# Will this change to a Trainium2 kernel pass its check?

The kernel runs 3 model parts in a row (fnetb, mingru, cerebras) on the 8 cores of one Trainium2 chip. It is written with Tile and Bass and kept as a source tree under src/, which a build step joins into one file. The check builds it, runs it in the instruction-level simulator with the race detector on, and compares the outputs with a reference. The source before the change passes.

## The change

~~~diff
--- a/src/cerebras/dense.py
+++ b/src/cerebras/dense.py
@@ -29,7 +29,7 @@
 def down(core):
     c, mem, out = core, core.mem, core.bank[0][:, 0:192]
     w = c.stream.use(*(f"cd{k}" for k in range(6)))
-    wait(c.PE, *c.late.now)
+    wait(c.PE, *c.last.now)
     c.PE.matmul(out, lhsT=mem["ones"][:], rhs=mem["end_bias"][:], start=True, stop=False)
     for n, (first, last) in enumerate(PARTS):
         wait(c.PE, *c.links.hidden[n].now)
--- a/src/cerebras/heads.py
+++ b/src/cerebras/heads.py
@@ -32,7 +32,7 @@
 def value(core):
     c, mem, out = core, core.mem, ring.take(core, 4)[0:64, 0:384]
     w = c.stream.use(*(f"cv{k}" for k in range(3)))
-    wait(c.PE, *c.late.now)
+    wait(c.PE, *c.last.now)
     c.PE.matmul(out, lhsT=mem["ones"][:, 0:64], rhs=mem["v_bias"][:], start=True, stop=False)
     for k in range(12):
         ins = c.PE.matmul(out, lhsT=mem["h_t"][:, k, :], rhs=w[k // 4][:, k % 4, :], start=False, stop=k == 11)
--- a/src/common/core.py
+++ b/src/common/core.py
@@ -9,16 +9,16 @@
         nc = tc.nc
         self.PE, self.ACT, self.DVE, self.POOL, self.SP = nc.tensor, nc.scalar, nc.vector, nc.gpsimd, nc.sync
         self.pe, self.act, self.dve, self.pool = (Tick(tc, n) for n in ("pe", "act", "dve", "pool"))
-        self.first, self.early, self.small, self.late = (Tick(tc, n) for n in ("first", "early", "small", "late"))
+        self.first, self.early, self.small, self.last = (Tick(tc, n) for n in ("first", "early", "small", "last"))
         self.table = [Tick(tc, f"table{i}") for i in range(7)]
         self.mem = Arena(nc)
         self.bank = self.mem.banks
         self.columns = Columns(self)
         self.stream = Stream(self)
         self.links = Links(self)
-        self.listed = [self.pe, self.act, self.dve, self.pool, self.first, self.early, self.small, self.late]
+        self.listed = [self.pe, self.act, self.dve, self.pool, self.first, self.early, self.small, self.last]
         self.listed += self.table + self.stream.ticks
-        self.together = [self.first, self.early, self.small, self.late, *self.table]
+        self.together = [self.first, self.early, self.small, self.last, *self.table]
         self.free = {}
         self.marks = {}
         self.evacuated = [[] for _ in range(8)]
--- /dev/null
+++ b/src/common/held.py
@@ -0,0 +1,15 @@
+def held(eng, value, most):
+    reg = eng.alloc_register()
+    eng.reg_mov(reg, value)
+    return eng.snap(reg, donate=True).with_bounds(min_val=0, max_val=most)
+class Places:
+    def __init__(self, eng, rank):
+        half = rank % 2
+        self.first = {n: held(eng, half * n, n) for n in (6, 12)}
+        self.second = {n: held(eng, (1 - half) * n, n) for n in (6, 12)}
+        self.entering = held(eng, half * 24 + rank // 2, 27)
+class Late:
+    def __init__(self, eng, rank):
+        late = (rank + 6) // 8
+        self.count, self.column = held(eng, late * 16, 16), held(eng, late * 128, 128)
+
--- a/src/mingru/carry.py
+++ b/src/mingru/carry.py
@@ -2,9 +2,8 @@
 from src.common.tick import wait
 A = mybir.AluOpType
 def in_order(core, tile, width):
-    half = core.rank % 2
-    flat = tile[:].rearrange("p s c -> p (s c)")
-    return flat[:, bass.ds(half * width, width)], flat[:, bass.ds((1 - half) * width, width)]
+    flat, places = tile[:].rearrange("p s c -> p (s c)"), core.places
+    return flat[:, bass.ds(places.first[width], width)], flat[:, bass.ds(places.second[width], width)]
 def join(core, v):
     c, V, step = core, core.DVE, core.mem["step"]
     first, second = in_order(c, c.mem["last"], 12)
@@ -24,20 +23,20 @@
     c.DVE.memset(mem["joined"][:], 0.0)
     c.cleared = c.dve.by(c.DVE.memset(mem["steps_t"][:, 0, :], 0.0))
     wait(c.POOL, c.dve, v)
-    c.links.gather(c.links.ends, mem["steps_t"][:, 1, :], mem["step_t"][:], pattern="R p f -> S (R p) f")
+    c.links.gather(c.links.ends, mem["steps_t"][:, 1, :], mem["step_t"][:], False, "R p f -> S (R p) f")
     c.holds(c.pe, *c.names("step", "ident32"), bank)
     c.holds(c.dve, mem["step_t"])
     c.holds(c.pool, mem["step_t"])
 def receive(core):
     c, mem, bank = core, core.mem, core.bank[0]
-    late = (c.rank + 6) // 8
-    wait(c.DVE, c.dve, c.cleared)
-    c.DVE.wait_ge(c.links.ends.sem, late * 16)
-    steps = mem["steps_t"][:].rearrange("p s f -> p (s f)")[:, bass.ds(late * 128, 128)]
-    wait(c.PE, c.dve, c.dve.by(c.DVE.tensor_copy(mem["picked"][:], steps)))
+    wait(c.POOL, c.dve, c.cleared)
+    c.POOL.wait_ge(c.links.ends.sem, c.late.count)
+    steps = mem["steps_t"][:].rearrange("p s f -> p (s f)")[:, bass.ds(c.late.column, 128)]
+    wait(c.PE, c.pool, c.pool.by(c.POOL.tensor_copy(mem["picked"][:], steps)))
     v = c.pe.by(c.PE.transpose(bank[:, 0:96], mem["picked"][:], mem["ident32"][0:96, 0:96]))
     c.holds(c.pe, mem["picked"], mem["ident32"], bank)
-    c.holds(c.dve, mem["steps_t"], mem["picked"])
+    c.holds(c.pool, mem["steps_t"], mem["picked"])
+    c.holds(c.dve, mem["steps_t"])
     return v
 def combine(core, received):
     c, V, out, joined = core, core.DVE, core.mem["carries"], core.mem["joined"]
@@ -49,7 +48,7 @@
     wait(V, c.dve, v)
     v = c.dve.by(V.tensor_tensor_scan(out[:], joined[:, 1, :], joined[:, 0, :], 0.0, op0=A.mult, op1=A.add))
     wait(V, c.dve, v)
-    entering = out[:, bass.ds(c.rank % 2 * 24 + c.rank // 2, 6, step=4)]
+    entering = out[:, bass.ds(c.places.entering, 6, step=4)]
     first, second = in_order(c, c.mem["carry"], 6)
     ends, _ = in_order(c, c.mem["last"], 12)
     V.tensor_copy(first, entering)
--- a/src/mingru/out.py
+++ b/src/mingru/out.py
@@ -8,7 +8,7 @@
     if s == 0:
         terms.append((mem["ident"][:], lambda h: mem["keep"][:, 384 * h : 384 * h + 384], None))
         if bias:
-            terms.append((mem["ones"][:], lambda h: mem[bias][:, 384 * h : 384 * h + 384], c.late.now))
+            terms.append((mem["ones"][:], lambda h: mem[bias][:, 384 * h : 384 * h + 384], c.last.now))
     counts = sums.product(c, s, terms)
     c.holds(c.pe, mem["hidden"])
     if s == 0:
--- a/src/mingru/trail.py
+++ b/src/mingru/trail.py
@@ -1,22 +1,27 @@
 from concourse import mybir
 from src.common.tick import wait
 A = mybir.AluOpType
+POOLED = 4
 def prepare(core, sided):
-    c, mem, V = core, core.mem, core.DVE
-    wait(V, c.act, sided)
-    for f in range(6):
-        for name in ("product", "state"):
-            t = mem[name][:, f, :]
-            v = c.dve.by(V.tensor_tensor(t, t, mem["side"][:, f, :], op=A.mult))
-    c.holds(c.dve, *c.names("product", "state", "side"))
-    return v
+    c, mem, counts = core, core.mem, []
+    for eng, tick, chunks in ((c.DVE, c.dve, range(POOLED)), (c.POOL, c.pool, range(POOLED, 6))):
+        wait(eng, c.act, sided)
+        for f in chunks:
+            for name in ("product", "state"):
+                t = mem[name][:, f, :]
+                ins = eng.tensor_tensor(t, t, mem["side"][:, f, :], op=A.mult)
+        counts.append(tick.by(ins))
+        c.holds(tick, *c.names("product", "state", "side"))
+    return counts
 def trail(core, carried, prepared):
     c, mem, V = core, core.mem, core.DVE
-    wait(V, c.dve, max(carried, prepared))
+    wait(V, c.dve, max(carried, prepared[0]))
     counts = {}
     for s in (1, 0):
         at = slice(128 * s, 128 * s + 128)
         for f in range(6):
+            if f == POOLED:
+                wait(V, c.pool, prepared[1])
             ins = V.scalar_tensor_tensor(mem["hidden"][:, f, at], mem["product"][:, f, at], mem["carry"][:, s, f : f + 1], mem["state"][:, f, at], op0=A.mult, op1=A.add)
             counts[s, f] = c.dve.by(ins)
     c.holds(c.dve, *c.names("product", "state", "carry", "hidden"))
--- a/src/plan.py
+++ b/src/plan.py
@@ -19,7 +19,7 @@
     first = (("gain_row", "fnetb_g_b0"), ("bias_row", "fnetb_b_b0"), ("down_bias", "fnetb_b_m0down"))
     last = (("out_bias", "mingru_b_o"), ("v_bias", "cerebras_b_v"), ("o_bias", "cerebras_b_o"), ("end_bias", "cerebras_b_down"))
     early_rows = core.columns.loads(0) + [lambda v=v: consts.put(core, core.early, *v) for v in first]
-    small = core.columns.loads(1) + [lambda v=v: consts.put(core, core.late, *v) for v in last]
+    small = core.columns.loads(1) + [lambda v=v: consts.put(core, core.last, *v) for v in last]
     tables, up, down, gates, sides = fnetb.tables(ins), fnetb.up(ins), fnetb.down(ins), mingru.gates(ins), mingru.sides(ins)
     gated, gated_down, heads, dense = mingru.up(ins), mingru.down(ins), cerebras.heads(ins), cerebras.dense(ins)
     first, y, o = [*up, *down, *keys(0, 2), *gates[:1]], sides[:3], sides[3:]
--- a/src/schedule.py
+++ b/src/schedule.py
@@ -6,6 +6,7 @@
 from src.common.arena import BF
 from src.common.core import Core
 from src.common.flip import flip
+from src.common.held import Late, Places
 from src.common.ready import preload, spare, warm
 from src.common.tick import wait, waits
 from src.fnetb import angles, columns, config as fnetb, down, finish, tables, tokens, up
@@ -17,7 +18,7 @@
     plan.stream(c)
     c.turned, c.keys, c.pairs, c.scanned = [], Keys(c), 0, [0, 0]
     c.parts = [[c.nc.dram_tensor(f"gather{i}{n}", [256, 768], BF) for n in range(4)] for i in (0, 1)]
-    c.last = c.nc.dram_tensor("gather2", [128, 1536], BF)
+    c.third = c.nc.dram_tensor("gather2", [128, 1536], BF)
     with c.section("all layers"):
         fnet_layer(c)
         gates_part(c)
@@ -25,7 +26,7 @@
         attention(c, hand_over(c))
         dense_part(c)
     stores = [(outs[i][256 * n : 256 * n + 256, :], part[:, :]) for i, parts in enumerate(c.parts) for n, part in enumerate(parts)]
-    for some in (stores[:1], stores[1:7], stores[7:], [(outs[2][:, :], c.last[:, :])]):
+    for some in (stores[:1], stores[1:7], stores[7:], [(outs[2][:, :], c.third[:, :])]):
         store(c, some)
 def store(c, pairs):
     for arm in c.tc.SwitchCoreId([mybir.EngineType.SP], n=128):
@@ -41,7 +42,8 @@
     tables.load(c)
     c.stream.pump()
     consts.build(c)
-    c.rank = c.DVE.partition_id()
+    c.places = Places(c.DVE, c.DVE.partition_id())
+    c.late = Late(c.POOL, c.POOL.partition_id())
     warm(c, 36)
     c.links.greet(c.table[1].now)
     spare(c)
@@ -103,8 +105,10 @@
     carry.exchange(c, joined)
     c.stream.pump()
     prepared = trail.prepare(c, sided)
-    c.keys.flip("aaaaaaaaaa")
-    counts = trail.trail(c, carry.combine(c, carry.receive(c)), prepared)
+    c.keys.flip("aaaaaa")
+    received = carry.receive(c)
+    c.keys.flip("aaaa")
+    counts = trail.trail(c, carry.combine(c, received), prepared)
     warm(c, 10)
     c.stream.pump()
     product = lambda s: out.product(c, s, "go", 6, lambda f: (c.dve, counts[s, f]), "out_bias")
@@ -126,6 +130,7 @@
 def hand_over(c):
     summed = sums.receive(c, 3)
     a, d = sums.copy(c, 0, c.mem["keep"], [n for _, n in summed])
+    wait(c.POOL, *c.links.cast.now)
     wait(c.POOL, c.act, a)
     wait(c.POOL, c.dve, d)
     keep = c.mem["keep"]
@@ -177,5 +182,5 @@
     dense.up(c, ready)
     c.holds(c.pool, c.parts[1][3])
     warm(c, 24)
-    last.finish(c, dense.down(c), c.last)
+    last.finish(c, dense.down(c), c.third)
 
~~~

## Review

The change moves the carry pick from DVE to POOL, keeps offsets in registers, splits the trail preparation and renames two attributes. This first look asks where src/schedule.py sets c.rank and c.last.

~~~text
$ cat -n src/schedule.py | sed -n '1,80p'
1	from concourse import mybir
2	from src import plan
3	from src.cerebras import config as cerebras, dense, finish as last, heads, intake, mix, out as output, prepare, scores, weights, widen
4	from src.cerebras.keys import BANKS, Keys
5	from src.common import consts, norm, sums
6	from src.common.arena import BF
7	from src.common.core import Core
8	from src.common.flip import flip
9	from src.common.ready import preload, spare, warm
10	from src.common.tick import wait, waits
11	from src.fnetb import angles, columns, config as fnetb, down, finish, tables, tokens, up
12	from src.mingru import carry, config as mingru, gates, out, scan, sides, trail, up as gated
13	F = mybir.ActivationFunctionType
14	def run(tc, ins, outs):
15	    c = Core(tc, ins, outs)
16	    plan.place(c)
17	    plan.stream(c)
18	    c.turned, c.keys, c.pairs, c.scanned = [], Keys(c), 0, [0, 0]
19	    c.parts = [[c.nc.dram_tensor(f"gather{i}{n}", [256, 768], BF) for n in range(4)] for i in (0, 1)]
20	    c.last = c.nc.dram_tensor("gather2", [128, 1536], BF)
21	    with c.section("all layers"):
22	        fnet_layer(c)
23	        gates_part(c)
24	        gated_part(c)
25	        attention(c, hand_over(c))
26	        dense_part(c)
27	    stores = [(outs[i][256 * n : 256 * n + 256, :], part[:, :]) for i, parts in enumerate(c.parts) for n, part in enumerate(parts)]
28	    for some in (stores[:1], stores[1:7], stores[7:], [(outs[2][:, :], c.last[:, :])]):
29	        store(c, some)
30	def store(c, pairs):
31	    for arm in c.tc.SwitchCoreId([mybir.EngineType.SP], n=128):
32	        if arm.logical % 8 == 0:
33	            for out, source in pairs:
34	                c.SP.dma_start(out=out, in_=source, max_dma_last_dim=1536)
35	def send_rows(c, i):
36	    v = c.links.to_root(i, lambda r: c.parts[i][r // 2][128 * (r % 2) : 128 * (r % 2) + 128, :], c.mem["keep"][:])
37	    c.rows_sent = (c.pool, v)
38	    c.holds(c.pool, c.mem["keep"], *c.parts[i])
39	def fnet_layer(c):
40	    consts.load(c)
41	    tables.load(c)
42	    c.stream.pump()
43	    consts.build(c)
44	    c.rank = c.DVE.partition_id()
45	    warm(c, 36)
46	    c.links.greet(c.table[1].now)
47	    spare(c)
48	    angles.turn(c, 0)
49	    angles.turn(c, 1)
50	    for k in range(8):
51	        if k + 2 < 8:
52	            angles.turn(c, k + 2)
53	        tokens.add(c, k)
54	    ready = tokens.evacuate(c)
55	    sums.send(c, 0, columns.product(c, 1, ready))
56	    columns.product(c, 0, ready)
57	    c.columns.build(0)
58	    preload(c, F.Gelu_apprx_tanh)
59	    summed = sums.receive(c, 0)
60	    c.stream.pump()
61	    xt = c.mem["xt0"]
62	    ready = turn_over(c, 0, summed, fnetb.EPS, True, xt, fnetb.GAIN, fnetb.BIAS, idle=16)
63	    hid = up.up(c, xt, ready, lambda: (tables.spread_rows(c), prepare.build(c)))
64	    c.stream.pump()
65	    sums.send(c, 1, down.product(c, 1, xt, hid[1]))
66	    c.columns.build(1)
67	    gates.biases(c)
68	    down.product(c, 0, xt, hid[0])
69	def turn_over(c, e, ready, eps, centred, xt, gain, bias=None, keep=None, idle=0):
70	    pieces = norm.halves(c)
71	    v = norm.stats(c, pieces, eps, centred, ready, keep)
72	    warm(c, idle)
73	    if centred:
74	        d, a = norm.scale(c, pieces, centred, v)
75	        flipped = flip(c, xt, [(c.dve, d), (c.act, a)], c.mem["rows"], c.mem["ident"], gain, bias)
76	    else:
77	        flipped = flip(c, xt, [(c.dve, norm.diagonal(c, v)), (c.act, c.kept)], keep, c.mem["diag"], gain)
78	    warm(c, 12)
79	    return sums.share(c, e, xt, flipped)
80	def gates_part(c):
~~~

Lines 1 to 68 show c.rank set by c.DVE.partition_id at line 44 and c.last as a DRAM tensor at line 20. This look asks what stands around the carry exchange and hand_over in the rest of the file.

~~~text
$ cat -n src/schedule.py | sed -n '80,159p'
80	def gates_part(c):
81	    mem = c.mem
82	    summed = sums.receive(c, 1)
83	    c.stream.pump()
84	    c.keys.flip("aaaa")
85	    v = norm.stats(c, norm.halves(c), fnetb.EPS, True, summed)
86	    kept = finish.rows(c, v)
87	    c.keys.flip("aaaa")
88	    v = finish.mean_square(c, kept, mingru.EPS)
89	    c.keys.flip("a")
90	    warm(c, 28)
91	    flipped = flip(c, mem["xt1"], [(c.dve, norm.diagonal(c, v))], mem["keep"], mem["diag"], mingru.GAIN)
92	    c.keys.flip("dd")
93	    ready = sums.share(c, 1, mem["xt1"], flipped)
94	    send_rows(c, 0)
95	    c.holds(c.dve, mem["keep"])
96	    c.holds(c.act, mem["keep"])
97	    preload(c, F.Sigmoid)
98	    gates.forget_and_feed(c, mem["xt1"], 0, ready[0])
99	    begun = sides.begin(c, mem["xt1"])
100	    gates.forget_and_feed(c, mem["xt1"], 1, ready[1])
101	    joined = carry.join(c, scan.ends(c))
102	    sided = sides.end(c, mem["xt1"], begun)
103	    carry.exchange(c, joined)
104	    c.stream.pump()
105	    prepared = trail.prepare(c, sided)
106	    c.keys.flip("aaaaaaaaaa")
107	    counts = trail.trail(c, carry.combine(c, carry.receive(c)), prepared)
108	    warm(c, 10)
109	    c.stream.pump()
110	    product = lambda s: out.product(c, s, "go", 6, lambda f: (c.dve, counts[s, f]), "out_bias")
111	    sums.send(c, 2, product(1))
112	    product(0)
113	def gated_part(c):
114	    mem = c.mem
115	    c.keys.flip("adadadada")
116	    summed = sums.receive(c, 2)
117	    c.stream.pump()
118	    wait(c.ACT, *c.rows_sent)
119	    ready = turn_over(c, 2, summed, mingru.EPS, False, mem["xt0"], mingru.MLP_GAIN, keep=mem["keep"], idle=24)
120	    counts = gated.up(c, mem["xt0"], ready)
121	    c.stream.pump()
122	    product = lambda s: out.product(c, s, "md", 8, lambda f: (c.dve, counts[f // 2, s]))
123	    sums.send(c, 3, product(1))
124	    product(0)
125	    c.keys.flip("adadad")
126	def hand_over(c):
127	    summed = sums.receive(c, 3)
128	    a, d = sums.copy(c, 0, c.mem["keep"], [n for _, n in summed])
129	    wait(c.POOL, c.act, a)
130	    wait(c.POOL, c.dve, d)
131	    keep = c.mem["keep"]
132	    c.stream.pump()
133	    of = lambda t, r: t[64 * (r % 2) : 64 * (r % 2) + 64]
134	    c.links.fan_out(c.links.rows, c.mem["row_in"][:], lambda r: of(keep[:], r))
135	    counted = norm.stats(c, [keep[:, 0:384], keep[:, 384:768]], cerebras.EPS, True, [(c.act, a), (c.dve, d)])
136	    wait(c.POOL, c.dve, counted)
137	    stat = c.mem["stat"][:, 0:4]
138	    v = c.links.fan_out(c.links.stats, c.mem["stat_in"][:, 0:4], lambda r: of(stat, r), (c.links.rows, c.links.stats))
139	    c.sliced = c.links.fan_out(c.links.slices, c.mem["x_slice"][:], lambda r: keep[:, 192 * (r % 4) : 192 * (r % 4) + 192], (c.links.slices,))
140	    c.holds(c.pool, *c.names("keep", "row_in", "x_slice", "stat", "stat_in"))
141	    c.holds(c.dve, keep)
142	    return v
143	def attention(c, arrived):
144	    mem = c.mem
145	    send_rows(c, 1)
146	    c.stream.pump()
147	    c.keys.flip("aaaaaaadadad")
148	    assert c.keys.n == BANKS
149	    c.stream.pump()
150	    normalized = intake.normalize(c, arrived)
151	    warm(c, 24)
152	    ready = intake.flip(c, normalized)
153	    warm(c, 12)
154	    q, k = heads.query_and_key(c, ready)
155	    preload(c, F.Exp)
156	    multiplied = scores.multiply(c, q, k)
157	    scored = scores.cached(c, c.keys, q)
158	    new = scores.new(c, multiplied)
159	    c.stream.pump()
~~~

The renames turn the tick late into last and hand c.late to a new class. This look asks which lines of src use late, last or rank as an attribute, and whether one keeps an old name.

~~~text
$ grep -rnE '\.(late|last|rank|third|places|entering|cast|listed|together)\b' src
src/schedule.py:20:    c.last = c.nc.dram_tensor("gather2", [128, 1536], BF)
src/schedule.py:28:    for some in (stores[:1], stores[1:7], stores[7:], [(outs[2][:, :], c.last[:, :])]):
src/schedule.py:44:    c.rank = c.DVE.partition_id()
src/schedule.py:180:    last.finish(c, dense.down(c), c.last)
src/common/core.py:12:        self.first, self.early, self.small, self.late = (Tick(tc, n) for n in ("first", "early", "small", "late"))
src/common/core.py:19:        self.listed = [self.pe, self.act, self.dve, self.pool, self.first, self.early, self.small, self.late]
src/common/core.py:20:        self.listed += self.table + self.stream.ticks
src/common/core.py:21:        self.together = [self.first, self.early, self.small, self.late, *self.table]
src/common/core.py:39:        for t in c.listed:
src/common/core.py:47:            n = tick.n if tick in c.together else n
src/common/core.py:49:        for t in c.listed:
src/common/exchange.py:20:        self.sent, self.lent, self.cast, self.read = (tick(n) for n in ("sent", "lent", "cast", "read"))
src/common/exchange.py:39:        G.remote_dma_broadcast_einops(theirs, mine, arrived.sem, self.cast.sem, repeat=pattern)
src/common/exchange.py:40:        self.cast.arrives(G.remote_dma_broadcast_local_sem_inc)
src/common/exchange.py:43:            wait(G, *self.cast.now)
src/plan.py:22:    small = core.columns.loads(1) + [lambda v=v: consts.put(core, core.late, *v) for v in last]
src/mingru/out.py:11:            terms.append((mem["ones"][:], lambda h: mem[bias][:, 384 * h : 384 * h + 384], c.late.now))
src/mingru/carry.py:5:    half = core.rank % 2
src/mingru/carry.py:33:    late = (c.rank + 6) // 8
src/mingru/carry.py:52:    entering = out[:, bass.ds(c.rank % 2 * 24 + c.rank // 2, 6, step=4)]
src/cerebras/dense.py:32:    wait(c.PE, *c.late.now)
src/cerebras/heads.py:35:    wait(c.PE, *c.late.now)
~~~

The carry exchange is one place where the change moves work between engines. This look asks what src/mingru/carry.py waits for and holds in the version before the change.

~~~text
$ cat -n src/mingru/carry.py | sed -n '1,70p'
1	from concourse import bass, mybir
2	from src.common.tick import wait
3	A = mybir.AluOpType
4	def in_order(core, tile, width):
5	    half = core.rank % 2
6	    flat = tile[:].rearrange("p s c -> p (s c)")
7	    return flat[:, bass.ds(half * width, width)], flat[:, bass.ds((1 - half) * width, width)]
8	def join(core, v):
9	    c, V, step = core, core.DVE, core.mem["step"]
10	    first, second = in_order(c, c.mem["last"], 12)
11	    two = lambda ap: ap.rearrange("p (k f) -> p k f", k=2)
12	    wait(V, c.dve, v)
13	    v = c.dve.by(V.tensor_tensor(two(step[:]), two(first), second[:, 6:12].unsqueeze(1).broadcast_to([128, 2, 6]), op=A.mult))
14	    wait(V, c.dve, v)
15	    v = c.dve.by(V.tensor_tensor(step[:, 0:6], step[:, 0:6], second[:, 0:6], op=A.add))
16	    c.holds(c.dve, step, c.mem["last"])
17	    return v
18	def exchange(core, v):
19	    c, mem, bank = core, core.mem, core.bank[0]
20	    wait(c.PE, c.dve, v)
21	    w = c.pe.by(c.PE.transpose(bank[0:12, 0:128], mem["step"][:], mem["ident32"][:]))
22	    wait(c.DVE, c.pe, w)
23	    v = c.dve.by(c.DVE.tensor_copy(mem["step_t"][:], bank[0:12, 0:128]))
24	    c.DVE.memset(mem["joined"][:], 0.0)
25	    c.cleared = c.dve.by(c.DVE.memset(mem["steps_t"][:, 0, :], 0.0))
26	    wait(c.POOL, c.dve, v)
27	    c.links.gather(c.links.ends, mem["steps_t"][:, 1, :], mem["step_t"][:], pattern="R p f -> S (R p) f")
28	    c.holds(c.pe, *c.names("step", "ident32"), bank)
29	    c.holds(c.dve, mem["step_t"])
30	    c.holds(c.pool, mem["step_t"])
31	def receive(core):
32	    c, mem, bank = core, core.mem, core.bank[0]
33	    late = (c.rank + 6) // 8
34	    wait(c.DVE, c.dve, c.cleared)
35	    c.DVE.wait_ge(c.links.ends.sem, late * 16)
36	    steps = mem["steps_t"][:].rearrange("p s f -> p (s f)")[:, bass.ds(late * 128, 128)]
37	    wait(c.PE, c.dve, c.dve.by(c.DVE.tensor_copy(mem["picked"][:], steps)))
38	    v = c.pe.by(c.PE.transpose(bank[:, 0:96], mem["picked"][:], mem["ident32"][0:96, 0:96]))
39	    c.holds(c.pe, mem["picked"], mem["ident32"], bank)
40	    c.holds(c.dve, mem["steps_t"], mem["picked"])
41	    return v
42	def combine(core, received):
43	    c, V, out, joined = core, core.DVE, core.mem["carries"], core.mem["joined"]
44	    steps = c.bank[0][:, 0:72].rearrange("p (g h k) -> p h k g", g=3, h=2)
45	    wait(V, c.pe, received)
46	    for k in (0, 1):
47	        to = joined[:, k, :].rearrange("p (h f g) -> p h f g", h=2, g=4)[:, :, :, 1:4]
48	        v = c.dve.by(V.tensor_copy(to, steps[:, :, 6 * k : 6 * k + 6]))
49	    wait(V, c.dve, v)
50	    v = c.dve.by(V.tensor_tensor_scan(out[:], joined[:, 1, :], joined[:, 0, :], 0.0, op0=A.mult, op1=A.add))
51	    wait(V, c.dve, v)
52	    entering = out[:, bass.ds(c.rank % 2 * 24 + c.rank // 2, 6, step=4)]
53	    first, second = in_order(c, c.mem["carry"], 6)
54	    ends, _ = in_order(c, c.mem["last"], 12)
55	    V.tensor_copy(first, entering)
56	    v = c.dve.by(V.tensor_tensor(second, entering, ends[:, 6:12], op=A.mult))
57	    wait(V, c.dve, v)
58	    v = c.dve.by(V.tensor_tensor(second, second, ends[:, 0:6], op=A.add))
59	    c.holds(c.dve, out, joined, *c.names("carry", "last"), c.bank[0])
60	    return v
~~~

The grep shows ten uses that the diff renames: core.py 12, 19, 21, plan.py 22, out.py 11, dense.py 32, heads.py 35, schedule.py 20, 28, 180. The renames leave no old use on these lines. Open hazards: cast wait dropped, step_t reuse, POOL blocked on ends, registers, product and state halves, picked. What do gather's flag and the cast tick do?

~~~text
$ cat -n src/common/exchange.py | sed -n '1,80p'
1	from concourse.libnrt import PhysicalAddress
2	from concourse.replica_groups import get_dma_mask_from_physical, logical_to_physical_core_id
3	from src.common.tick import Tick, wait
4	ARMS = 128
5	def route(arm, rank):
6	    there = PhysicalAddress.from_phys(logical_to_physical_core_id(arm.logical - arm.logical % 8 + rank))
7	    return dict(pid=there.pnc, routing_id=there.rid, dma_engine_mask=get_dma_mask_from_physical(arm.pa.phys, there.phys))
8	def engines(to):
9	    return bin(to["dma_engine_mask"]).count("1")
10	def share_out(arm, rank):
11	    to, narrow = route(arm, rank), min(route(arm, r)["dma_engine_mask"] for r in range(8))
12	    if to["dma_engine_mask"] != narrow:
13	        to["dma_engine_mask"] &= ~narrow
14	    assert engines(to) == 8, to
15	    return to
16	class Links:
17	    def __init__(self, core):
18	        tick = lambda name: Tick(core.tc, name, fresh=True)
19	        self.core = core
20	        self.sent, self.lent, self.cast, self.read = (tick(n) for n in ("sent", "lent", "cast", "read"))
21	        self.pair, self.shared = ([tick(f"{n}{e}") for e in range(4)] for n in ("pair", "shared"))
22	        self.ends, self.mix, self.x = (tick(n) for n in ("ends_in", "mix_in", "x_in"))
23	        self.hidden = [tick(f"hidden_in{n}") for n in range(4)]
24	        self.rows, self.stats, self.slices = (tick(n) for n in ("rows_in", "stats_in", "slices_in"))
25	        self.calm = tick("calm")
26	        self.hello = tick("hello")
27	        self.root = [tick(f"root{i}") for i in range(3)]
28	        self.reads = dict.fromkeys(range(8), 0)
29	        self.waited = dict.fromkeys(range(8), 0)
30	    def to_pair(self, arrived, read, theirs, mine):
31	        c = self.core
32	        for arm in c.POOL.switch_core_id(n=ARMS):
33	            c.POOL.remote_dma(theirs, mine, arrived.sem, read.sem, **route(arm, arm.logical % 8 ^ 1))
34	        arrived.arrives(16)
35	        read.arrives(16)
36	        return c.pool.by(c.POOL.nop())
37	    def gather(self, arrived, theirs, mine, settle=True, pattern="R p f -> S p R f"):
38	        c, G = self.core, self.core.POOL
39	        G.remote_dma_broadcast_einops(theirs, mine, arrived.sem, self.cast.sem, repeat=pattern)
40	        self.cast.arrives(G.remote_dma_broadcast_local_sem_inc)
41	        arrived.arrives(16)
42	        if settle:
43	            wait(G, *self.cast.now)
44	        c.pool.by(G.nop())
45	    def arms(self, send, landed=None):
46	        c, after = self.core, dict(self.reads)
47	        for arm in c.POOL.switch_core_id(n=ARMS):
48	            rank = arm.logical % 8
49	            after[rank] = self.reads[rank] + send(arm, rank)
50	            if landed:
51	                if after[rank] > self.waited[rank]:
52	                    c.POOL.wait_ge(self.read.sem, after[rank])
53	                landed(rank)
54	        self.reads = after
55	        if landed:
56	            self.waited = dict(after)
57	        return c.pool.by(c.POOL.nop())
58	    def transfer(self, arm, rank, arrived, theirs, mine, by=route):
59	        to = by(arm, rank)
60	        self.core.POOL.remote_dma(theirs, mine, arrived.sem, self.read.sem, **to)
61	        return engines(to)
62	    def fan_out(self, arrived, theirs, mine, await_=()):
63	        G, transfer = self.core.POOL, self.transfer
64	        def send(arm, rank):
65	            return sum(transfer(arm, r, arrived, theirs, mine(r), share_out) for r in range(8)) if rank == 0 else 0
66	        def landed(rank):
67	            for tick in await_:
68	                G.wait_ge(tick.sem, 8)
69	        return self.arms(send, landed if await_ else None)
70	    def calm_down(self):
71	        self.arms(lambda arm, rank: 0, lambda rank: self.core.POOL.nop().then_inc(self.calm.sem, 1) if rank else None)
72	    def to_root(self, i, theirs, mine):
73	        G, arrived = self.core.POOL, self.root[i]
74	        send = lambda arm, rank: self.transfer(arm, 0, arrived, theirs(rank), mine)
75	        return self.arms(send, lambda rank: G.wait_ge(arrived.sem, 96) if rank == 0 else None)
76	    def greet(self, after):
77	        c, t = self.core, self.core.mem["hello"]
78	        v = c.dve.by(c.DVE.memset(t[:, 0:8], 0.0))
79	        wait(c.POOL, c.dve, v)
80	        wait(c.POOL, *after)
~~~

Exchange.py lines 39 to 44 show that settle=False drops the POOL wait on cast, so POOL reaches the nop of line 44 without waiting for cast. This look asks which rows give a region and an offset, and so which tiles share bytes with step_t, steps_t and picked.

~~~text
$ grep -rnE '"(act|ring|const|keys|values)", [0-9]|"(act|ring)",|step_t|steps_t|picked' src
src/common/core.py:11:        self.pe, self.act, self.dve, self.pool = (Tick(tc, n) for n in ("pe", "act", "dve", "pool"))
src/common/stream.py:76:        load.tensor = c.mem.place(load.name, "ring", load.at % UNITS * UNIT, load.shape)
src/common/shared.py:3:    "xt0": ("act", 0, (128, 2, 6, 128), BF), "xt1": ("act", 3072, (128, 2, 6, 128), BF), "hidden": ("act", 6144, (128, 12, 256), BF),
src/common/shared.py:4:    "send": ("act", 12288, (128, 768), BF), "rows": ("act", 13824, (128, 768), BF), "keep": ("act", 15360, (128, 768), BF),
src/common/shared.py:5:    **{f"recv{e}": ("act", 16896 + 1536 * e, (128, 768), BF) for e in range(4)},
src/common/shared.py:6:    "stat": ("act", 39424, (128, 8), F32), "raw": ("act", 39456, (128, 12), F32), "spare": ("act", 39520, (128, 8), F32),
src/common/shared.py:7:    "square_sums": ("act", 39552, (128, 2), F32), "diag": ("act", 13824, (128, 128), BF),
src/common/consts.py:5:    "ident32": ("const", 0, (128, 128), F32), "ident": ("const", 512, (128, 128), BF), "ones": ("const", 1984, (1, 128), BF), "hello": ("const", 2240, (16, 16), BF),
src/common/columns.py:6:PLAN = {"cols": ("const", 1024, (128, 112), F32), "vecs0": ("const", 1472, (24, 128), BF), "vecs1": ("const", 1728, (84, 128), BF)}
src/fnetb/plan.py:4:    "cos_t": ("values", 0, (128, 2, 1024), BF), "sin_t": ("values", 4096, (128, 2, 1024), BF), "x_cols": ("values", 8192, (128, 8, 384), BF),
src/fnetb/plan.py:5:    "angles": ("values", 14336, (128, 8, 512), BF), "x_rows": ("values", LATER, (128, 768), BF), "mixed": ("values", LATER + 3072, (128, 3, 512), BF),
src/fnetb/plan.py:7:    "wide": ("values", LATER + 9216, (128, 768), F32), "gain_row": ("act", 23040, (1, 768), BF), "bias_row": ("act", 24576, (1, 768), BF),
src/fnetb/plan.py:8:    "down_bias": ("const", 2304, (1, 768), BF),
src/mingru/plan.py:10:    "step_t": ("act", 35680, (12, 128), F32), "steps_t": ("act", 31584, (96, 2, 128), F32), "picked": ("act", 32608, (96, 128), F32), "opened": ("act", 3072, (128, 2, 256), BF),
src/mingru/plan.py:11:    "forget_bias": ("const", 5376, (128, 12), F32), "out_bias": ("const", 3840, (1, 768), BF),
src/mingru/carry.py:23:    v = c.dve.by(c.DVE.tensor_copy(mem["step_t"][:], bank[0:12, 0:128]))
src/mingru/carry.py:25:    c.cleared = c.dve.by(c.DVE.memset(mem["steps_t"][:, 0, :], 0.0))
src/mingru/carry.py:27:    c.links.gather(c.links.ends, mem["steps_t"][:, 1, :], mem["step_t"][:], pattern="R p f -> S (R p) f")
src/mingru/carry.py:29:    c.holds(c.dve, mem["step_t"])
src/mingru/carry.py:30:    c.holds(c.pool, mem["step_t"])
src/mingru/carry.py:36:    steps = mem["steps_t"][:].rearrange("p s f -> p (s f)")[:, bass.ds(late * 128, 128)]
src/mingru/carry.py:37:    wait(c.PE, c.dve, c.dve.by(c.DVE.tensor_copy(mem["picked"][:], steps)))
src/mingru/carry.py:38:    v = c.pe.by(c.PE.transpose(bank[:, 0:96], mem["picked"][:], mem["ident32"][0:96, 0:96]))
src/mingru/carry.py:39:    c.holds(c.pe, mem["picked"], mem["ident32"], bank)
src/mingru/carry.py:40:    c.holds(c.dve, mem["steps_t"], mem["picked"])
src/cerebras/plan.py:3:    "v_bias": ("const", 5440, (1, 384), BF), "o_bias": ("const", 6208, (1, 192), BF), "ones32": ("const", 6592, (128, 1), F32),
src/cerebras/plan.py:4:    "quarter": ("const", 6624, (128, 192), BF),
src/cerebras/plan.py:5:    "flipped_keys": ("keys", 0, (128, 192, 128), BF), "values": ("values", 0, (128, 48, 512), BF),
src/cerebras/plan.py:6:    "row_in": ("act", 16896, (64, 768), BF), "rows_in": ("act", 23040, (64, 768), BF), "stat_in": ("act", 39584, (64, 8), F32),
src/cerebras/plan.py:7:    "all_mix": ("act", 26112, (128, 8, 192), BF),
src/cerebras/plan.py:8:    "all_x": ("act", 18432, (128, 8, 102), F32), "x_sent": ("act", 29600, (128, 102), F32), "h_t": ("act", 3072, (128, 12, 64), BF), "q_t": ("act", 4608, (128, 192), BF),
src/cerebras/plan.py:9:    "k_t": ("act", 4992, (128, 192), BF), "qk": ("act", 5376, (128, 192), F32), "new_v": ("act", 36608, (64, 384), BF),
src/cerebras/plan.py:10:    "spread": ("act", 37376, (64, 3, 64), BF), "scores": ("act", 0, (128, 192), F32), "weights": ("act", 768, (64, 384), BF),
src/cerebras/plan.py:11:    "fourfold": ("act", 23040, (64, 3, 4, 128), BF), "weights_t": ("act", 34656, (128, 4, 192), BF), "mix_t": ("act", 36192, (128, 192), BF),
src/cerebras/plan.py:12:    "x_own": ("act", 37760, (128, 192), F32), "end_bias": ("act", 30368, (1, 192), BF),
src/cerebras/plan.py:13:    "x_slice": ("act", 30752, (128, 192), BF), "peak": ("act", 31136, (64, 16), F32), "y_own": ("act", 31200, (128, 192), BF),
src/cerebras/plan.py:14:    "wide_rows": ("act", 31584, (128, 1536), BF), "h2_t": ("act", 0, (128, 12, 128), BF), "hidden3": ("act", 3072, (128, 6, 128), BF),
src/cerebras/plan.py:15:    "all_hidden0": ("act", 6144, (128, 8, 128), BF), "all_hidden1": ("act", 8192, (128, 8, 256), BF),
src/cerebras/plan.py:16:    "all_hidden2": ("act", 12288, (128, 8, 256), BF), "all_hidden3": ("act", 16384, (128, 8, 128), BF),
~~~

The rows show step_t at act 35680 to 36192, steps_t at 31584 to 32608, picked at 32608 to 33120, with 128 columns of 4 bytes in step_t and picked and two slots of 128 in steps_t. weights_t spans 34656 to 36192 over step_t; wide_rows is at 31584. A further hazard: four key flips now stand between the PE write of bank 0 and the DVE read in combine. This look asks which banks src/cerebras/keys.py uses.

~~~text
$ cat -n src/cerebras/keys.py | sed -n '1,60p'
1	from src.common import ring
2	from src.common.tick import wait
3	BANKS = 48
4	class Keys:
5	    def __init__(self, core):
6	        self.core, self.n = core, 0
7	    def flip(self, engines):
8	        c = self.core
9	        out = c.mem["flipped_keys"][:]
10	        for letter in engines:
11	            i, part = divmod(self.n, 3)
12	            w, at = c.stream.use(f"key{i}"), 4 + self.n % 4
13	            bank = ring.take(c, at)
14	            for s in range(4):
15	                to = bank[:].rearrange("p (f s n) -> p s f n", f=4, s=4)[:, s]
16	                ins = c.PE.matmul(to, lhsT=w[:, part, 128 * s : 128 * s + 128], rhs=c.mem["ident"][:].rearrange("p (f n) -> p f n", f=4), start=True, stop=True)
17	            v = c.pe.by(ins)
18	            c.holds(c.pe, bank, c.mem["ident"], c.stream.by_name[f"key{i}"].tensor)
19	            if part == 2:
20	                c.stream.free(f"key{i}")
21	            eng, tick = (c.ACT, c.act) if letter == "a" else (c.DVE, c.dve)
22	            wait(eng, c.pe, v)
23	            piece = out[:, 4 * self.n : 4 * self.n + 4, :].rearrange("p f s -> p (f s)")
24	            tick.by(eng.copy(piece, bank[:]) if letter == "a" else eng.tensor_copy(piece, bank[:]))
25	            ring.done(c, at, tick)
26	            c.holds(tick, c.mem["flipped_keys"])
27	            self.n += 1
~~~

Keys.py line 12 puts each key flip on bank 4 + n % 4, so the flips never write bank 0 by that line. POOL now rewrites product and state chunks 4 and 5. This look asks which engines write and read them before, in src/mingru/scan.py.

~~~text
$ cat -n src/mingru/scan.py | sed -n '1,60p'
1	from concourse import mybir
2	from src.common.tick import wait
3	A = mybir.AluOpType
4	def products(core, slot, f, decay):
5	    out = core.mem["product"][:, f, 128 * slot : 128 * slot + 128]
6	    core.DVE.tensor_tensor_scan(out, decay, decay, 1.0, op0=A.mult, op1=A.bypass)
7	def states(core, slot, f, decay, feed, fed):
8	    c, V, out = core, core.DVE, core.mem["state"][:, f, 128 * slot : 128 * slot + 128]
9	    wait(V, c.dve, fed)
10	    return c.dve.by(V.tensor_tensor_scan(out, decay, feed, 0.0, op0=A.mult, op1=A.add))
11	def ends(core):
12	    c, V, mem = core, core.DVE, core.mem
13	    at_end = lambda t: mem[t][:].rearrange("p f (s t) -> p s f t", s=2)[:, :, :, 127]
14	    wait(V, *c.dve.now)
15	    V.tensor_copy(mem["last"][:, :, 6:12], at_end("product"))
16	    v = c.dve.by(V.tensor_copy(mem["last"][:, :, 0:6], at_end("state")))
17	    c.holds(c.dve, *c.names("product", "state", "last"))
18	    return v
~~~

Side is the other operand of the split preparation, and the POOL branch waits on c.act at sided alone. This look asks which engine writes side in src/mingru/sides.py and which count sides.end returns.

~~~text
$ cat -n src/mingru/sides.py | sed -n '1,60p'
1	from concourse import mybir
2	from src.common import ring
3	from src.common.project import project, tokens
4	from src.common.tick import wait
5	from src.mingru.gates import weight
6	SILU = mybir.ActivationFunctionType.Silu
7	def fill(core, xt, i, pieces):
8	    bank = ring.take(core, i)
9	    for n, (f, slot) in enumerate(pieces):
10	        ins = project(core, bank[:, 128 * n : 128 * n + 128], weight(core, "gy", f), xt, slot)
11	    return core.pe.by(ins)
12	def begin(core, xt):
13	    core.stream.use(*(f"gy{k}" for k in range(3)))
14	    return fill(core, xt, 4, [(f, 0) for f in range(4)])
15	def end(core, xt, begun):
16	    c, side = core, core.mem["side"]
17	    counts = [begun, fill(c, xt, 5, [(4, 0), (4, 1), (5, 0), (5, 1)]), fill(c, xt, 6, [(f, 1) for f in range(4)])]
18	    c.stream.free(*(f"gy{k}" for k in range(3)))
19	    outs = (side[:, 0:4, tokens(0)], side[:, 4:6, :], side[:, 0:4, tokens(1)])
20	    for i, (v, out) in enumerate(zip(counts, outs)):
21	        wait(c.ACT, c.pe, v)
22	        c.act.by(c.ACT.activation(out, c.bank[4 + i][:].rearrange("p (a t) -> p a t", a=out.shape[1]), SILU))
23	        ring.done(c, 4 + i, c.act)
24	    c.holds(c.pe, xt, *c.bank[4:8])
25	    c.holds(c.act, side)
26	    return c.act.n
~~~

This look asks for the old text of prepare and trail.

~~~text
$ cat -n src/mingru/trail.py | sed -n '1,30p'
1	from concourse import mybir
2	from src.common.tick import wait
3	A = mybir.AluOpType
4	def prepare(core, sided):
5	    c, mem, V = core, core.mem, core.DVE
6	    wait(V, c.act, sided)
7	    for f in range(6):
8	        for name in ("product", "state"):
9	            t = mem[name][:, f, :]
10	            v = c.dve.by(V.tensor_tensor(t, t, mem["side"][:, f, :], op=A.mult))
11	    c.holds(c.dve, *c.names("product", "state", "side"))
12	    return v
13	def trail(core, carried, prepared):
14	    c, mem, V = core, core.mem, core.DVE
15	    wait(V, c.dve, max(carried, prepared))
16	    counts = {}
17	    for s in (1, 0):
18	        at = slice(128 * s, 128 * s + 128)
19	        for f in range(6):
20	            ins = V.scalar_tensor_tensor(mem["hidden"][:, f, at], mem["product"][:, f, at], mem["carry"][:, s, f : f + 1], mem["state"][:, f, at], op0=A.mult, op1=A.add)
21	            counts[s, f] = c.dve.by(ins)
22	    c.holds(c.dve, *c.names("product", "state", "carry", "hidden"))
23	    c.free["values, second half"] = [c.dve.now]
24	    return counts
~~~

Scan.py and exchange lines show product, state and last settled on DVE before the step_t count that POOL waits for; sides.py 26 covers side; trail.py 23, which gives the count that frees the second half of values, stays behind the pool wait. This look asks where gather and remote DMA helpers are called and with which settle flag.

~~~text
$ grep -rnE 'links\.(gather|to_pair|arms|fan_out|to_root|transfer|calm_down)\(|"(weights_t|picked|steps_t|step_t)"\]|wide_rows' src
src/schedule.py:36:    v = c.links.to_root(i, lambda r: c.parts[i][r // 2][128 * (r % 2) : 128 * (r % 2) + 128, :], c.mem["keep"][:])
src/schedule.py:134:    c.links.fan_out(c.links.rows, c.mem["row_in"][:], lambda r: of(keep[:], r))
src/schedule.py:138:    v = c.links.fan_out(c.links.stats, c.mem["stat_in"][:, 0:4], lambda r: of(stat, r), (c.links.rows, c.links.stats))
src/schedule.py:139:    c.sliced = c.links.fan_out(c.links.slices, c.mem["x_slice"][:], lambda r: keep[:, 192 * (r % 4) : 192 * (r % 4) + 192], (c.links.slices,))
src/schedule.py:172:    c.links.calm_down()
src/common/sums.py:28:    c.links.to_pair(c.links.pair[e], c.links.sent, into[:], out[:])
src/common/sums.py:42:    c.links.to_pair(c.links.shared[e], c.links.lent, xt[:, 1], xt[:, 0])
src/mingru/carry.py:23:    v = c.dve.by(c.DVE.tensor_copy(mem["step_t"][:], bank[0:12, 0:128]))
src/mingru/carry.py:25:    c.cleared = c.dve.by(c.DVE.memset(mem["steps_t"][:, 0, :], 0.0))
src/mingru/carry.py:27:    c.links.gather(c.links.ends, mem["steps_t"][:, 1, :], mem["step_t"][:], pattern="R p f -> S (R p) f")
src/mingru/carry.py:29:    c.holds(c.dve, mem["step_t"])
src/mingru/carry.py:30:    c.holds(c.pool, mem["step_t"])
src/mingru/carry.py:36:    steps = mem["steps_t"][:].rearrange("p s f -> p (s f)")[:, bass.ds(late * 128, 128)]
src/mingru/carry.py:37:    wait(c.PE, c.dve, c.dve.by(c.DVE.tensor_copy(mem["picked"][:], steps)))
src/mingru/carry.py:38:    v = c.pe.by(c.PE.transpose(bank[:, 0:96], mem["picked"][:], mem["ident32"][0:96, 0:96]))
src/mingru/carry.py:39:    c.holds(c.pe, mem["picked"], mem["ident32"], bank)
src/mingru/carry.py:40:    c.holds(c.dve, mem["steps_t"], mem["picked"])
src/cerebras/mix.py:15:                lhsT, rhs = mem["values"][:, q, 128 * s : 128 * s + 128], mem["weights_t"][:, s, 4 * q : 4 * q + 4]
src/cerebras/mix.py:27:    c.links.gather(c.links.mix, mem["all_mix"][:], mem["mix_t"][:])
src/cerebras/widen.py:7:    c, mem, x, rows = core, core.mem, core.mem["all_x"], core.mem["wide_rows"]
src/cerebras/widen.py:26:            ins = c.PE.matmul(c.bank[j][:, 128 * i : 128 * i + 128], lhsT=mem["wide_rows"][:, at : at + 128], rhs=mem["ident"][:], start=True, stop=True)
src/cerebras/widen.py:36:    c.holds(c.pe, *c.names("wide_rows", "ident"), *c.bank[0:4])
src/cerebras/plan.py:14:    "wide_rows": ("act", 31584, (128, 1536), BF), "h2_t": ("act", 0, (128, 12, 128), BF), "hidden3": ("act", 3072, (128, 6, 128), BF),
src/cerebras/dense.py:24:        c.links.gather(c.links.hidden[n], theirs[:], mine, settle=n == 3)
src/cerebras/finish.py:9:    c.links.to_root(2, lambda r: gather[:, 192 * r : 192 * r + 192], mem["y_own"][:])
src/cerebras/weights.py:45:        out = mem["weights_t"][:, 2 * half : 2 * half + 2, :]
src/cerebras/out.py:28:    c.links.gather(c.links.x, mem["all_x"][:], x[:])
~~~

The gathers stand at carry.py 27, mix.py 27, dense.py 24 and out.py 28, so before hand_over the ends gather feeds cast. This look asks how the intake waits for the arrived count, which is a POOL count issued after the new cast wait, and who writes weights_t.

~~~text
$ grep -rnE 'arrived|weights_t|c\.sliced' src/cerebras
src/cerebras/mix.py:15:                lhsT, rhs = mem["values"][:, q, 128 * s : 128 * s + 128], mem["weights_t"][:, s, 4 * q : 4 * q + 4]
src/cerebras/mix.py:19:    c.holds(c.pe, *c.names("new_v", "spread", "values", "weights_t"), out)
src/cerebras/intake.py:5:def normalize(core, arrived):
src/cerebras/intake.py:8:        wait(eng, c.pool, arrived)
src/cerebras/plan.py:11:    "fourfold": ("act", 23040, (64, 3, 4, 128), BF), "weights_t": ("act", 34656, (128, 4, 192), BF), "mix_t": ("act", 36192, (128, 192), BF),
src/cerebras/weights.py:45:        out = mem["weights_t"][:, 2 * half : 2 * half + 2, :]
src/cerebras/weights.py:48:    c.holds(c.dve, *c.names("weights_t", "quarter"), c.bank[0], c.bank[3])
src/cerebras/out.py:7:    wait(c.PE, c.pool, c.sliced)
~~~

Intake.py 8 waits for arrived. Lines for register lifetime and for POOL's operand rules were not read, so they stay open. Does the changed kernel pass the check?

## Verdict

1. The change moves the carry pick and preparation of chunks 4 and 5 to POOL, keeps offsets in registers, renames late and last, and drops settle for the ends gather.
2. In-flight step_t: exchange.py 43 waited for cast. hand_over now does so before the fan_out calls. step_t is act 35680 to 36192; of the printed act rows, weights_t (34656 to 36192) covers it. intake.py 8 waits for arrived, a POOL count after the cast wait; the link to the weights_t write is likely. Among printed gathers, mix, x and hidden follow.
3. Pick: POOL waits for cleared and ends; PE waits for POOL. Ranks 0 and 1 keep threshold 0, the others 16. No cycle was found: the gather precedes the wait on POOL.
4. Bank 0: keys.py 12 puts moved flips on banks 4 to 7; the step_t copy out of bank 0 precedes POOL's pick.
5. product and state: scan.py writes and reads them on DVE before the step_t count POOL waited for in exchange; side waits for sided. DVE waits for prepared[1] before chunk 4, so trail.py 23 still covers POOL.
6. Offsets equal the old ones: entering at most 24 + 3 = 27, last element 27 + 5 * 4 = 47.
7. Register lifetime across POOL arms and POOL operand rules stay open, weighed as the largest risk; likely harmless.

Forecast: passes.

## The check

~~~text
tile_stack_fnetb_mingru_cerebras.py: 51 modules, 1704 lines
Relative error of output 0 in the simulator: 3.646e-03
Relative error of output 1 in the simulator: 6.453e-03
Relative error of output 2 in the simulator: 7.492e-03
1 passed
~~~

## What the pass rests on

The kernel passed, so registers and POOL operands held. Among the orders of the change are the PE wait on POOL's pick in carry.py, the DVE wait on prepared[1] in trail.py and the cast wait in hand_over. This look asks what docs say of how the race detector judges a missing order.

~~~text
$ grep -rnE '[Rr]ace ?[Cc]ondition|race detector|vector clock|happens.before|uninitialized' docs
(library or docs, not printed)
~~~

This look asks which lines of the passed src/mingru/carry.py hold the waits and the pick.

~~~text
$ grep -rnE 'wait|picked|received' src/mingru/carry.py
2:from src.common.tick import wait
11:    wait(V, c.dve, v)
13:    wait(V, c.dve, v)
19:    wait(c.PE, c.dve, v)
21:    wait(c.DVE, c.pe, w)
25:    wait(c.POOL, c.dve, v)
32:    wait(c.POOL, c.dve, c.cleared)
33:    c.POOL.wait_ge(c.links.ends.sem, c.late.count)
35:    wait(c.PE, c.pool, c.pool.by(c.POOL.tensor_copy(mem["picked"][:], steps)))
36:    v = c.pe.by(c.PE.transpose(bank[:, 0:96], mem["picked"][:], mem["ident32"][0:96, 0:96]))
37:    c.holds(c.pe, mem["picked"], mem["ident32"], bank)
38:    c.holds(c.pool, mem["steps_t"], mem["picked"])
41:def combine(core, received):
44:    wait(V, c.pe, received)
48:    wait(V, c.dve, v)
50:    wait(V, c.dve, v)
56:    wait(V, c.dve, v)
~~~

By docs/trainium-docs/memories/02-psum.md, the simulator's race detector raises PsumBankConflict when two engines access the same PSUM bank and 32-partition quadrant with no order between them, even on different bytes; the carry.py lines showed the pick and its wait at 35 and the transpose at 36. Which failure comes when PE does not wait for the pick on POOL?

The PE wait at carry.py line 35 orders the transpose of picked after POOL's copy, which itself follows the clearing of steps_t and, on ranks 2 to 7, the arrival of ends. Through the same chain it keeps the transpose's write of bank 0 behind the DVE copy of step_t out of that bank. Without it PE goes on after six key flips and likely reads picked at act 32608 before POOL has written it, so the check should stop with an unordered pair on picked or bank 0.

~~~diff
--- a/src/mingru/carry.py
+++ b/src/mingru/carry.py
@@ -32,7 +32,7 @@
     wait(c.POOL, c.dve, c.cleared)
     c.POOL.wait_ge(c.links.ends.sem, c.late.count)
     steps = mem["steps_t"][:].rearrange("p s f -> p (s f)")[:, bass.ds(c.late.column, 128)]
-    wait(c.PE, c.pool, c.pool.by(c.POOL.tensor_copy(mem["picked"][:], steps)))
+    c.pool.by(c.POOL.tensor_copy(mem["picked"][:], steps))
     v = c.pe.by(c.PE.transpose(bank[:, 0:96], mem["picked"][:], mem["ident32"][0:96, 0:96]))
     c.holds(c.pe, mem["picked"], mem["ident32"], bank)
     c.holds(c.pool, mem["steps_t"], mem["picked"])
~~~

The check should fail in the run: the race detector should name the PE transpose at carry.py line 36 against POOL's tensor_copy.

~~~text
tile_stack_fnetb_mingru_cerebras.py: 51 modules, 1704 lines
E   concourse.bass_interp.WorkerRaceCondition: Worker process crashed during simulation: 5 (exit code 1), 6 (exit code 1), 8 (exit code 1)
E   Worker 5 raised bass_rust.PsumBankConflict: PSUM bank conflict (core 4): PE WRITE(bank0) and the earlier DVE READ(bank0) both use PSUM bank 0, partitions 0-31, and nothing orders them: the earlier instruction is DVE instruction #112 and engine PE is only synchronized with DVE instructions through #111. Two engines may not access one 2048-byte PSUM bank within the same 32-partition quadrant at the same time, reads included and whether or not their bytes overlap (here partitions 0-11 on DVE and 0-127 on PE): the bank is one single-ported RAM per partition and the hardware does not arbitrate. On trn2 the NEFF runs to completion and NRT reports TRAINIUM_NC_ERROR_TYPE_PSUM_COLLISION (NRT_EXEC_COMPLETED_WITH_ERR, code 1004), a colliding read can return corrupted data and a colliding Activation or DVE write is mostly dropped; measured for every pairing of a PE write, an Activation read or write and a DVE read or write in one block, clean across quadrants and across banks. Order the two with a semaphore wait, or put them on different banks. (neuron-cc's scheduler fences such pairs, in a 
E   Prior Instruction I-3485 : DVE TensorCopy wait:S[pe]>=60 out=[dt.float32@timed_kernel/step_t_139_set:[[128, 12], [1, 128]]] in=[dt.float32@bank0_set:[[512, 12], [1, 128]]]  update:S[dve]++1 layer=timed_kernel
E   Current Instruction I-3600 :  PE Matmult out=[dt.float32@bank0_set:[[512, 128], [1, 96]]] in=[dt.float32@timed_kernel/ident32_94_set:[[128, 96], [1, 96]], dt.float32@timed_kernel/picked_141_set:[[128, 96], [1, 128]]] start_tensor_calc=True stop_tensor_calc=True is_transpose=True tile_size=(128, 128) tile_position=(0, 0)  update:S[pe]++1 layer=timed_kernel
E   Prior READ AP: PhysicalAccessPattern(ap=[[512, 12], [1, 128]], offset=0, dtype=dt.float32, dynamic_ap_info=None, memref='bank0', memsetref='bank0_set', shape_register=None, bass_ap=None)
E   Current WRITE AP: PhysicalAccessPattern(ap=[[512, 128], [1, 96]], offset=0, dtype=dt.float32, dynamic_ap_info=None, memref='bank0', memsetref='bank0_set', shape_register=None, bass_ap=None)
E   Prior Instruction Traceback:
E     File "test_sim_stack_fnetb_mingru_cerebras.py", line 1161, in test_tile_stack_fnetb_mingru_cerebras
E       _rtest()
E     File "test_sim_stack_fnetb_mingru_cerebras.py", line 867, in test_tile_stack_fnetb_mingru_cerebras
E       _ret = tile_stack_fnetb_mingru_cerebras_kernel(tc, ins, outs)
E     File "src/main.py:17, in tile_stack_fnetb_mingru_cerebras_kernel
E       schedule__run(tc, ins, outs)
E     File "src/schedule.py:24, in schedule__run
E       schedule__gates_part(c)
E     File "src/schedule.py:105, in schedule__gates_part
E       mingru_carry__exchange(c, joined)
E     File "src/mingru/carry.py:22, in mingru_carry__exchange
E       v = c.dve.by(c.DVE.tensor_copy(mem["step_t"][:], bank[0:12, 0:128]))
E   Current Instruction Traceback:
E     File "test_sim_stack_fnetb_mingru_cerebras.py", line 1161, in test_tile_stack_fnetb_mingru_cerebras
E       _rtest()
E     File "test_sim_stack_fnetb_mingru_cerebras.py", line 867, in test_tile_stack_fnetb_mingru_cerebras
E       _ret = tile_stack_fnetb_mingru_cerebras_kernel(tc, ins, outs)
E     File "src/main.py:17, in tile_stack_fnetb_mingru_cerebras_kernel
E       schedule__run(tc, ins, outs)
E     File "src/schedule.py:24, in schedule__run
E       schedule__gates_part(c)
E     File "src/schedule.py:109, in schedule__gates_part
E       received = mingru_carry__receive(c)
E     File "src/mingru/carry.py:36, in mingru_carry__receive
E       v = c.pe.by(c.PE.transpose(bank[:, 0:96], mem["picked"][:], mem["ident32"][0:96, 0:96]))
E   (The other workers' errors are in this exception's `raised`, and on stderr.)
1 failed
~~~

## Why

In src/mingru/carry.py, PE waits for POOL's copy into picked before its transpose writes bank 0. POOL has by then waited for the DVE copy of step_t out of bank 0, so this wait also orders the bank. The changed kernel passed with it; with it removed, worker 5 raised PsumBankConflict between that DVE read and the PE write. The runs do not isolate the order on picked, the cast wait in hand_over, the split preparation or the registers.

The forecast for the removal slipped in pairing the transpose with POOL's copy: the printed error pairs it with the DVE copy of step_t.

In these runs, the transpose of picked into bank 0 held where PE waited for the copy into picked, on DVE before the change and on POOL after it, and failed without that wait.

Read before the verdict: src/schedule.py:1-80, src/schedule.py:80-159, src/mingru/carry.py:1-70, src/common/exchange.py:1-80, src/cerebras/keys.py:1-60, src/mingru/scan.py:1-60, src/mingru/sides.py:1-60, src/mingru/trail.py:1-30.
